# Will this change to a Trainium2 kernel pass its check?

The kernel runs 3 model parts in a row (falcon3, mt5d, qwen306) on the 8 cores of one Trainium2 chip. It is written with Tile and Bass and kept as a source tree under src/, which a build step joins into one file. The check builds it, runs it in the instruction-level simulator with the race detector on, and compares the outputs with a reference. The source before the change passes.

## The change

~~~diff
--- a/src/common/exchange.py
+++ b/src/common/exchange.py
@@ -30,7 +30,11 @@
         cc, out = self.cc, self.env.sb[dst][:]
         self.hear(word)
         inc = cc.remote_dma_broadcast_einops(out, src, remote_sem=data, **{how: pattern})
-        cc.wait_inc(data, inc, acquire=[out])
+        if name in ("mix1", "x11", "first"):
+            for k in range(8):
+                cc.wait_inc(data, 2, block_collective=True, acquire=[out] if k == 7 else [])
+        else:
+            cc.wait_inc(data, inc, acquire=[out])
     def collect(self, name, src):
         dst, word, data = self.live.pop(name)
         self.env.lend(src)
~~~

## Review

The change replaces one wait on the data semaphore by eight waits of 2 for three exchange names. What do the lines of src/common/exchange.py show about the send, the hear step, the collect step and the semaphores?

~~~text
$ cat -n src/common/exchange.py | sed -n '1,70p'
1	from concourse import mybir
2	from concourse.replica_groups import get_cc_xor_peer_info
3	from src.common.arena import F32
4	GROUPS = [list(range(8))]
5	ARMS = 128
6	class Exchanges:
7	    def __init__(self, env, cc, declared):
8	        self.env, self.cc, self.declared, self.taken, self.live = env, cc, declared, 0, {}
9	    def sem(self):
10	        self.taken += 1
11	        return self.cc.sems[self.taken - 1]
12	    def open(self, pairs):
13	        outs = [self.env.sb[dst][:] for _, dst in pairs]
14	        new = [out for out, (_, dst) in zip(outs, pairs) if dst not in self.declared]
15	        word = []
16	        if any(dst not in self.declared for _, dst in pairs):
17	            sem = self.sem()
18	            self.cc.shared_outs = (*self.cc.shared_outs, *new)
19	            signal = self.cc.remote_sem_update_broadcast(sem, release=new)
20	            word.append((sem, signal.ins.remote_sem_inc()))
21	        for name, dst in pairs:
22	            self.live[name] = (dst, word, self.sem())
23	    def hear(self, word):
24	        if word:
25	            self.cc.wait_inc(*word.pop(), block_collective=True, acquire=[self.env.sb["words"][:]])
26	    def send(self, name, src, how, pattern):
27	        dst, word, data = self.live.pop(name)
28	        self.env.lend(src)
29	        self.env.weaver.carries[dst] = name
30	        cc, out = self.cc, self.env.sb[dst][:]
31	        self.hear(word)
32	        inc = cc.remote_dma_broadcast_einops(out, src, remote_sem=data, **{how: pattern})
33	        cc.wait_inc(data, inc, acquire=[out])
34	    def collect(self, name, src):
35	        dst, word, data = self.live.pop(name)
36	        self.env.lend(src)
37	        cc, out, arrivals = self.cc, self.env.sb[dst][:], 0
38	        self.hear(word)
39	        self.env.nc.gpsimd.tensor_copy(out[:, 0], src)
40	        for rank in range(1, 8):
41	            arrivals += get_cc_xor_peer_info(rank, rank).peer_dma_mask.bit_count()
42	        for arm in self.env.tc.SwitchCoreId([mybir.EngineType.Pool], n=ARMS):
43	            rank = arm.logical % 8
44	            if rank == 0:
45	                cc.wait_inc(data, arrivals, acquire=[out])
46	            else:
47	                to = get_cc_xor_peer_info(arm.logical, rank)
48	                cc.remote_dma(
49	                    out[:, rank], src, remote_sem=data, pid=to.peer_pid, routing_id=to.peer_routing_id,
50	                    dma_engine_mask=to.peer_dma_mask,
51	                )
52	def open(env, *pairs):
53	    env.exchanges.open(pairs)
54	def clear(env, dst):
55	    env.nc.gpsimd.memset(env.sb[dst][:], 0.0)
56	def gather(env, name, src):
57	    env.exchanges.send(name, src, "repeat", "R p f -> S p R f")
58	def collect(env, name, src):
59	    env.exchanges.collect(name, src)
60	def spread(env, name, src):
61	    env.exchanges.send(name, src, "rearrange", "R p (S f) -> S p R f")
62	def sum8(env, recv, rows, cols, bank, name="sum"):
63	    ps = env.ps.tile([rows, cols], F32, bank, name)
64	    for r in range(8):
65	        env.nc.tensor.matmul(ps[:], lhsT=env.sb["ident"][0:rows, 0:rows], rhs=recv[:, r, :], start=r == 0, stop=r == 7)
66	    return ps
~~~

The lines show that send at line 33 waits once for inc, and line 45 of collect waits for a summed arrivals. The hazards opened: the total 16 against inc; a wait of 2 that is met by partial arrivals; block_collective acting on other engines or cores; eight waits against one semaphore. Who defines wait_inc and block_collective in lib?

~~~text
$ grep -rnE 'block_collective|def wait_inc' lib/concourse
(library or docs, not printed)
~~~

The grep for wait_inc pointed to lib/concourse/tile.py lines 727 to 806. Which lines of src carry the names mix1, x11 or "first", and what sends them?

~~~text
$ grep -rnE 'mix1"|x11|"first"|'"'"'first'"'"'|exchange\.(gather|spread|collect|send)|f"(mix|x)\{' src
src/schedule.py:24:    exchange.open(env, ("first", "m_firstall"), *parts[0], *parts[1], ("m0_s", "m_mixall0_s"))
src/schedule.py:35:        env.stream.open("first")
src/qwen306/blocks.py:19:    exchange.gather(env, "q0", sb["q_send0"][:].rearrange("p k b -> p (k b)"))
src/qwen306/blocks.py:53:    exchange.gather(env, "q1", sb["q_send1"][:].rearrange("p k b -> p (k b)"))
src/mt5d/plan.py:75:            env.stream.add(f"{buf}{i}", v[:, :, env.ds(at * n, n)], ("first", "last")[i])
src/mt5d/plan.py:77:        env.stream.add(f"m_wd{i}", v[:, env.ds(at * 2, 2), :], ("first", "last")[i])
src/mt5d/attention.py:97:    exchange.gather(env, f"m{i}_{b.name}", out[:].rearrange("p m t -> p (m t)"))
src/mt5d/ffn.py:54:        exchange.spread(env, f"m2_{s}", sb[f"m_y_{s}"][:].rearrange("p r f -> p (r f)"))
src/mt5d/ffn.py:56:        exchange.gather(env, f"m2_{s}", sb[f"m_y_{s}"][:].rearrange("p r k -> p (r k)"))
src/mt5d/ffn.py:75:    exchange.gather(env, f"m3_{s}", sb[f"m_y1n_{s}"][:])
src/mt5d/tasks.py:12:    exchange.gather(env, "first", out[:])
src/mt5d/tasks.py:13:    env.weaver.signal("first", 8.0)
src/mt5d/tasks.py:20:    exchange.spread(env, name, out[:].rearrange("p r f -> p (r f)"))
src/mt5d/tasks.py:28:    exchange.gather(env, f"got:{name}", sb[f"m_{name}own"][:].rearrange("p k t -> p (k t)"))
src/mt5d/tasks.py:57:    yield "first"
src/falcon3/output.py:10:        exchange.spread(env, f"y0s_{b.name}", env.sb[f"f_y_{b.name}"][:].rearrange("p r f -> p (r f)"))
src/falcon3/output.py:23:            exchange.collect(env, f"y0g_{b.name}", own[:])
src/falcon3/attention.py:25:    exchange.gather(env, f"mix{h}", sb[f"f_mix{h}"][:])
src/falcon3/attention.py:26:    env.weaver.signal(f"mix{h}", 9.0)
src/falcon3/oproj.py:25:    exchange.gather(env, f"x1{h}", send[:])
src/falcon3/tasks.py:40:        exchange.open(env, (f"mix{h}", f"f_mixall{h}"))
src/falcon3/tasks.py:60:    yield f"mix{h}"
~~~

The opening of "first" is at src/schedule.py line 24. What does lib/concourse/tile.py say that a wait with block_collective executes, and what does it hold back?

~~~text
$ cat -n lib/concourse/tile.py | sed -n '727,806p'
(library or docs, not printed)
~~~

tile.py lines 727 to 806 show that block_collective makes each wait execute on Pool and hold this collective's later sends; gather at falcon3/attention.py:25, falcon3/oproj.py:25 and mt5d/tasks.py:12 sends the named exchanges. Which lines of lib/concourse define remote_wait_inc and remote_dma_broadcast_einops and the increment they give?

~~~text
$ grep -rnE 'def (remote_wait_inc|remote_dma_broadcast_einops|remote_dma_broadcast|remote_sem_inc|_announced|get_cc_xor_peer_info|remote_sem_update_broadcast)' lib/concourse
(library or docs, not printed)
~~~

Which lines of lib/concourse name races of semaphores, and do they treat a wait below the full count?

~~~text
$ grep -rnE '[Ss]em(aphore)?[ _-]?race|racy|partial (wait|arriv|count|sum)|could be (met|satisfied)|any of the|ambiguous' lib/concourse
(library or docs, not printed)
~~~

The grep for the definitions pointed to tile.py 952. What do the lines at tile.py 952 say of the increment that the broadcast returns?

~~~text
$ cat -n lib/concourse/tile.py | sed -n '950,1028p'
(library or docs, not printed)
~~~

tile.py 952 to 1009 shows that the broadcast returns trigger.ins.remote_sem_inc(), with no number there; Exchanges.sem gives each exchange its own slot. In src/mt5d/tasks.py, what work surrounds the send of first?

~~~text
$ cat -n src/mt5d/tasks.py | sed -n '1,75p'
1	from concourse import mybir
2	from src.common import exchange, gains
3	from src.common.exchange import sum8
4	from src.mt5d import attention, ffn, prepare
5	from src.mt5d import config as c
6	ALU = mybir.AluOpType
7	ACT = mybir.ActivationFunctionType
8	def send_first(env):
9	    y = env.sb["f_y_a"][:].rearrange("p r (m t) -> p (r m) t", m=2)
10	    out = env.sb["m_first"]
11	    env.nc.vector.tensor_copy(out[:].rearrange("p (k t) -> p k t", k=c.K), y[:, 0 : c.K, 0:16])
12	    exchange.gather(env, "first", out[:])
13	    env.weaver.signal("first", 8.0)
14	def send_part(env, i):
15	    name, n = c.PARTS[i]
16	    y = env.sb[("f_y_a", "f_y_b")[i]][:].rearrange("p r (m t) -> p (r m) t", m=2)[:, 0 : c.K, 0:n]
17	    out = env.sb[f"m_{name}"]
18	    by_core = out[:].rearrange("p r (k t) -> p k r t", k=c.K)
19	    env.nc.vector.tensor_copy(by_core, y.rearrange("p k (r t) -> p k r t", r=8))
20	    exchange.spread(env, name, out[:].rearrange("p r f -> p (r f)"))
21	    env.weaver.signal(name, 8.0)
22	def add_part(env, i, bank):
23	    name, n = c.PARTS[i]
24	    sb, own = env.sb, n // 8
25	    yield name
26	    total = sum8(env, sb[f"m_{name}all"], 128, c.K * own, bank, "x0")
27	    env.nc.vector.tensor_copy(sb[f"m_{name}own"][:].rearrange("p k t -> p (k t)"), total[:])
28	    exchange.gather(env, f"got:{name}", sb[f"m_{name}own"][:].rearrange("p k t -> p (k t)"))
29	    env.stream.note(f"m_{name}all")
30	    env.weaver.signal(f"got:{name}", 6.0)
31	    yield
32	def keep(env, to, got):
33	    env.nc.gpsimd.tensor_copy(to, got)
34	    yield
35	def block(env, b, banks):
36	    yield "hidden_a"
37	    prepare.zeros(env, b)
38	    gain, x0 = gains.of(env, "mt5d_g_a").unsqueeze(2).unsqueeze(3), env.sb["m_x0_w"]
39	    for i, (name, n) in enumerate(c.PARTS):
40	        yield f"got:{name}"
41	        cols = slice(128 * i, 128 * i + n)
42	        h, sq, all0 = (env.sb[f"m_{x}_w"][:, :, cols].rearrange("p k (r t) -> p k r t", r=8) for x in ("h", "sq", "x0"))
43	        got = env.sb[f"m_{name}got"][:].rearrange("p r (k t) -> p k r t", k=c.K)
44	        env.nc.vector.tensor_tensor(h, got, gain.to_broadcast([128, c.K, 8, n // 8]), ALU.mult)
45	        env.nc.scalar.activation(sq, got, ACT.Square)
46	        yield
47	        env.weaver.spawn(keep(env, all0, got))
48	    own = x0[:, :, attention.window(env, b, env.half_dve)]
49	    yield from attention.self_attention(env, b, own, banks)
50	    yield from attention.cross_attention(env, b, banks)
51	    yield from ffn.shares(env, b, banks)
52	    yield from ffn.output(env, b, banks)
53	def short(env, banks):
54	    sb, b = env.sb, c.BLOCKS["s"]
55	    yield "hidden_a"
56	    prepare.zeros(env, b)
57	    yield "first"
58	    total = sum8(env, sb["m_firstall"], 128, 96, banks[0], "x0")
59	    heard, x0 = total[:].rearrange("p (k t) -> p k t", k=c.K), sb["m_x0_s"][:]
60	    gain = gains.of(env, "mt5d_g_a").unsqueeze(2).to_broadcast([128, c.K, b.n])
61	    env.nc.vector.tensor_tensor(sb["m_h_s"][:], heard, gain, ALU.mult)
62	    env.nc.scalar.activation(sb["m_sq_s"][:], heard, ACT.Square)
63	    env.nc.vector.tensor_copy(x0, heard)
64	    yield
65	    yield from attention.self_attention(env, b, x0, banks)
66	    yield from attention.cross_attention(env, b, banks)
67	    yield from ffn.shares(env, b, banks)
~~~

Where in lib/concourse are counts of collective waits checked against what peers send, or intermediate waits refused or reported as races?

~~~text
$ grep -rnE 'class .*(Race|Hazard|Conflict|Unordered).*|[Ww]ait.*(reach|met|satisf)[a-z]* (by|from) .*(other|another|any)|SemaphoreRace|announce[sd]? (more|less|fewer|a total)|overshoot|count of arrivals' lib/concourse
(library or docs, not printed)
~~~

The grep named SemaphoreRace at race_detector.pyi line 42. What does that file say makes a wait on several increments a race?

~~~text
$ cat -n lib/concourse/race_detector.pyi | sed -n '30,109p'
(library or docs, not printed)
~~~

The stub names SemaphoreRace without its rule. Which lines of lib/concourse say that a wait below the total of unordered senders is ambiguous or allowed?

~~~text
$ grep -rnE '(unordered|concurrent|independent|racing) (increments?|updates?|senders|arrivals)|(increments?|arrivals|senders?).*(indistinguish|cannot tell|which (one|of)|whose|any order|either order)|intermediate (value|count)|(cannot|can'"'"'t|not) (say|tell) (which|whose)' lib/concourse
(library or docs, not printed)
~~~

The greps gave no rule on partial waits. An earlier grep pointed to rdh_reducescatter.py line 1139. What does it say about arrivals from independent cores on one semaphore?

~~~text
$ cat -n lib/concourse/kernels/custom_comms/rdh_reducescatter.py | sed -n '1115,1175p'
(library or docs, not printed)
~~~

rdh_reducescatter.py lines 1138 to 1141 warn that an early increment from an independent core can meet a wait meant for another, and that its semaphores are kept apart for this. The inc of a broadcast was not printed as a number. Does the detector report the waits below the total, or does the kernel pass?

## Verdict

1. The change replaces the one marker for inc (exchange.py line 33) by eight waits of 2 on the same slot for mix1, x11 and first; the eighth alone acquires out. tile.py lines 746 to 750 say that these execute on Pool.
2. Total: 8 times 2 is 16. tile.py line 1009 returns inc without a number, so inc equal to 16 is likely, not shown; this stays open.
3. Data: out is acquired at the last count, so readers such as sum8 of m_firstall (mt5d/tasks.py line 58) follow the full total if it is 16.
4. Deadlock: the waits are traced after this core's own send (line 32) and the token keeps them behind it, which tile.py lines 751 to 773 ask for. Later sends are held, but likely no peer needs them for this set. The whole Pool order was not read, so this is weighed as low.
5. Slot: lines 9 to 11 and 22 give each exchange its own semaphore, so other exchanges cannot reach the count.
6. The risk that weighs most: before, the wait needed the whole inc. Now waits at 2, 4 and on to 14 can be met by increments of whichever senders land first, and the remaining increments are not ordered with those waits. The detector's rule was not found in the lines read; a semaphore race is likely.

Forecast: semaphore race.

## The check

~~~text
tile_stack_falcon3_mt5d_qwen306.py: 39 modules, 2094 lines
E   concourse.bass_interp.WorkerRaceCondition: Worker process crashed during simulation: 1 (exit code 1), 2 (exit code 1), 3 (exit code 1), 4 (exit code 1), 5 (exit code 1), 6 (exit code 1), 7 (exit code 1), 8 (exit code 1)
E   Worker 1 raised bass_rust.SemaphoreRace: Pool (I-640) waits for semaphore $128 collective_2_88 >= 2, which can be met by core 0 (I-635) (incremented it to 2) and also by core 7 (I-635) (incremented it to 16): on hardware the wait may pass after either.
E   (The other workers' errors are in this exception's `raised`, and on stderr.)
1 failed
~~~

## Finding the cause

The run answered the open question: the detector reports the first wait, for at least 2 on collective_2_88, which core 0 or core 7 can meet, and core 7 brought the slot to 16. Does one executing wait for the whole inc remove that ambiguity while it still holds the later sends?

The message names Pool wait I-640 on semaphore $128 collective_2_88 for at least 2, which core 0's I-635 (count 2) and core 7's I-635 (count 16) can both meet. In src/common/exchange.py, send gives one slot to the broadcast, and all the cores' copies of it increment that slot with nothing ordering the senders. The loop that the change added waits there with block_collective=True, first for 2 and likely for 4, 6 and so on up to 16, since each call announces 2 more. A wait below the total does not say which sender has arrived, so it may pass after any of them. The old marker announced inc, the whole total, in one step. The added line with the 2 set the race off.

~~~diff
--- a/src/common/exchange.py
+++ b/src/common/exchange.py
@@ -31,8 +31,7 @@
         self.hear(word)
         inc = cc.remote_dma_broadcast_einops(out, src, remote_sem=data, **{how: pattern})
         if name in ("mix1", "x11", "first"):
-            for k in range(8):
-                cc.wait_inc(data, 2, block_collective=True, acquire=[out] if k == 7 else [])
+            cc.wait_inc(data, inc, block_collective=True, acquire=[out])
         else:
             cc.wait_inc(data, inc, acquire=[out])
     def collect(self, name, src):
~~~

The kernel likely passes: one wait for inc needs the arrivals of all senders, so no single sender's increment can be exchanged for another's. Pool still executes the wait for mix1, x11 and first, after its own send. The remaining risk is a deadlock from the order on Pool, which is unlikely.

~~~text
tile_stack_falcon3_mt5d_qwen306.py: 39 modules, 2093 lines
Relative error of output 0 in the simulator: 4.513e-03
Relative error of output 1 in the simulator: 7.275e-03
Relative error of output 2 in the simulator: 6.949e-03
1 passed
~~~

## Why

In src/common/exchange.py the changed send put eight executing waits of 2 on one slot in place of one wait_inc for inc, for mix1, x11 and first. The run failed with SemaphoreRace: Pool's I-640 waits for collective_2_88 >= 2, which core 0's I-635 (to 2) or core 7's I-635 (to 16) can meet. With one wait_inc for inc, still with block_collective=True and acquiring out, the kernel passed, so executing the wait was not what failed. The patch removed all eight waits together, so the runs do not show whether the later counts would be reported too. In these runs a wait for the first part of a broadcast's arrivals failed, while one wait_inc for the whole inc held, as a marker and as an executing wait.

Read before the verdict: src/common/exchange.py:1-70, lib/concourse/tile.py:727-806, lib/concourse/tile.py:950-1028, src/mt5d/tasks.py:1-75, lib/concourse/race_detector.pyi:30-109, lib/concourse/kernels/custom_comms/rdh_reducescatter.py:1115-1175.
